# Will this change to a Trainium2 kernel pass its check?

The kernel runs 3 model parts in a row (pythia1b, helium, granmoe) on the 8 cores of one Trainium2 chip. It is written with Tile and Bass and kept as a source tree under src/, which a build step joins into one file. The check builds it, runs it in the instruction-level simulator with the race detector on, and compares the outputs with a reference. The source before the change passes.

## The change

~~~diff
--- a/src/common/vectors.py
+++ b/src/common/vectors.py
@@ -16,16 +16,14 @@
     biases, count, raw = k.small["biases"], k.small["rest"], k.a["bias_raw"]
     for name, column in (("b_q", B_Q), ("b_k", B_K)):
         v = k.ins["pythia1b_" + name].rearrange("(t p) -> p t", p=P)
-        yield biases.mark(k.sp.dma_start(out=raw[:, column : column + 2], in_=v, allow_slow_non_contiguous=True))
+        yield biases.mark(k.act.dma_start(out=raw[:, column : column + 2], in_=v, allow_slow_non_contiguous=True))
     for name, column, width in (("b_v", B_V, 2), ("b_up", B_UP, 8), ("b_o", B_O, 2), ("b_down", B_DOWN, 2)):
         v = k.ins["pythia1b_" + name].rearrange("(p j) -> p j", p=P)
-        yield biases.mark(k.sp.dma_start(out=raw[:, column : column + width], in_=v))
+        yield biases.mark(k.act.dma_start(out=raw[:, column : column + width], in_=v))
     for n, name in enumerate(("cos", "sin")):
-        yield count.mark(k.sp.dma_start(out=k.a["g_trig"][:, n, :], in_=k.ins["granmoe_" + name].broadcast_to([P, 32])))
-    rank = k.sp.partition_id()
-    k.is_root = rank < 1
-    own = k.ins["pythia1b_x"][:, bass.ds(rank * OWN, OWN)].rearrange("(n p) d -> p n d", p=96)
-    yield count.mark(k.sp.dma_start(out=k.a["x_own"], in_=own))
+        yield count.mark(k.act.dma_start(out=k.a["g_trig"][:, n, :], in_=k.ins["granmoe_" + name].broadcast_to([P, 32])))
+    own = k.ins["pythia1b_x"][:, bass.ds(k.act.partition_id() * OWN, OWN)].rearrange("(n p) d -> p n d", p=96)
+    yield count.mark(k.act.dma_start(out=k.a["x_own"], in_=own))
 def spread_gains(k):
     k.bank(3)
     k.hold(k.pe, k.small["gains"].now())
--- a/src/pythia1b/prompt.py
+++ b/src/pythia1b/prompt.py
@@ -5,13 +5,12 @@
 UP_BANKS = (6, 7, 0, 2, 3, 4, 7, 0)
 def front(k):
     k.h_a_ready, k.h_m_ready, k.hid_ready, k.turned = [None] * 16, [None] * 16, {}, []
-    vectors.widen_biases(k)
     k.act.preload_act_table_set("natural_log_exp_and_others")
     warm(k, 44)
     norm.emit(k)
     vectors.spread_gains(k)
     warm(k, 52)
-def projections(k):
+def projections(k, small_loads):
     filled = {}
     for n in spread.ROW_ORDER:
         for pair in range(2):
@@ -19,6 +18,7 @@
     rope.tables(k)
     for pair in range(8):
         spread.evacuate(k, pair, filled[pair])
+        next(small_loads)
         for d in (2 * pair, 2 * pair + 1):
             project.values(k, d)
             if d == 15:
@@ -30,6 +30,8 @@
         if pair < 6:
             for n in spread.ROW_ORDER:
                 filled[pair + 2] = spread.transpose(k, n, pair + 2)
+    list(small_loads)
+    vectors.widen_biases(k)
     k.k_filled = k.done("pe", last)
     project.evacuate(k)
 def attention_and_up(k):
--- a/src/schedule.py
+++ b/src/schedule.py
@@ -19,6 +19,7 @@
         section.finish("w_o w_down", k.down_a_done)
         section.finish("x w_v w_q w_k h_a h_m", k.up_done)
         section.finish("w_gate", k.gate_up_done)
+        k.is_root = k.sp.partition_id() < 1
         store.rows_landed(k, section, "rows_b", "rows_b", exchange.sent(k, "part_h1"))
         section.finish("rows_a", k.piece_a[1])
     store.prompt_rows(k, 1, "rows_b")
@@ -41,14 +42,9 @@
     projections = load.projections(k)
     k.stream.feed(projections[:1], k.loaded["x0"])
     k.stream.feed(projections[1:2], k.loaded["x1"])
-    small = vectors.load_rest(k)
-    for big in projections[2:] + load.up(k):
-        k.stream.feed([big])
-        next(small, None)
-    list(small)
-    k.stream.feed(load.out(k) + g_load.projections(k) + g_load.past(k, "k_past", "k_past"))
+    k.stream.feed(projections[2:] + load.up(k) + load.out(k) + g_load.projections(k) + g_load.past(k, "k_past", "k_past"))
     prompt.front(k)
-    prompt.projections(k)
+    prompt.projections(k, vectors.load_rest(k))
     up = h_load.up_low(k) + h_load.up_high(k)
     k.stream.feed(h_load.gate(k) + up[:1], k.k_filled)
     prompt.attention_and_up(k)
~~~

## Review

The diff moves the small loads of vectors.load_rest from the sp queue to the act queue and moves widen_biases from the start of prompt.front to the end of the pair loop. The first question is what src/common/vectors.py does with biases, rest and bias_raw.

~~~text
$ cat -n src/common/vectors.py | sed -n '1,75p'
1	from concourse import bass
2	from src.common.kit import ALU
3	from src.common.shapes import OWN, P
4	from src.pythia1b.plan import B_DOWN, B_K, B_O, B_OUT, B_Q, B_UP, B_V
5	def load_gains(k):
6	    count = k.small["gains"]
7	    for n, name in enumerate(("g_a", "b_a", "g_m", "b_m")):
8	        v = k.ins["pythia1b_" + name].rearrange("(r c) -> r c", c=1024)
9	        count.mark(k.act.dma_start(out=k.a["rows_ln"][2 * n : 2 * n + 2, :], in_=v))
10	    for row, name in ((0, "helium_g_m"), (8, "granmoe_g_a")):
11	        v = k.ins[name].rearrange("(r c) -> r c", c=OWN)
12	        count.mark(k.act.dma_start(out=k.a["rows_rms"][row : row + v.shape[0], :], in_=v))
13	    for n, name in enumerate(("cos", "sin")):
14	        k.small["trig"].mark(k.act.dma_start(out=k.a["trig_raw"][:, :, n, :], in_=k.ins["pythia1b_" + name].rearrange("(n p) e -> p n e", p=P)))
15	def load_rest(k):
16	    biases, count, raw = k.small["biases"], k.small["rest"], k.a["bias_raw"]
17	    for name, column in (("b_q", B_Q), ("b_k", B_K)):
18	        v = k.ins["pythia1b_" + name].rearrange("(t p) -> p t", p=P)
19	        yield biases.mark(k.sp.dma_start(out=raw[:, column : column + 2], in_=v, allow_slow_non_contiguous=True))
20	    for name, column, width in (("b_v", B_V, 2), ("b_up", B_UP, 8), ("b_o", B_O, 2), ("b_down", B_DOWN, 2)):
21	        v = k.ins["pythia1b_" + name].rearrange("(p j) -> p j", p=P)
22	        yield biases.mark(k.sp.dma_start(out=raw[:, column : column + width], in_=v))
23	    for n, name in enumerate(("cos", "sin")):
24	        yield count.mark(k.sp.dma_start(out=k.a["g_trig"][:, n, :], in_=k.ins["granmoe_" + name].broadcast_to([P, 32])))
25	    rank = k.sp.partition_id()
26	    k.is_root = rank < 1
27	    own = k.ins["pythia1b_x"][:, bass.ds(rank * OWN, OWN)].rearrange("(n p) d -> p n d", p=96)
28	    yield count.mark(k.sp.dma_start(out=k.a["x_own"], in_=own))
29	def spread_gains(k):
30	    k.bank(3)
31	    k.hold(k.pe, k.small["gains"].now())
32	    out, column = k.a.bf16(3, P, 88), 0
33	    for name, rows, lanes in (("rows_ln", 8, 8), ("rows_rms", 12, 2)):
34	        source = k.a[name].rearrange("r (q j) -> r j q", j=lanes)
35	        for j in range(lanes):
36	            first = column + rows * j
37	            last = k.pe.transpose(out[:, first : first + rows], source[:, j, :], k.a["ident"][:rows, :rows])
38	        column += rows * lanes
39	    k.hold(k.act, k.done("pe", last))
40	    for first, width, lanes in ((0, 64, 8), (64, 24, 2)):
41	        sorted_in = k.a["gains"][:, first : first + width].rearrange("p (r j) -> p j r", j=lanes)
42	        last = k.act.copy(sorted_in, out[:, first : first + width].rearrange("p (j r) -> p j r", j=lanes))
43	    k.gains_made = k.done("act", last)
44	    k.release(3, k.gains_made)
45	def widen_biases(k):
46	    raw, wide = k.a["bias_raw"], k.a["bias"]
47	    k.hold(k.pool, k.small["biases"].now())
48	    k.settle("pool", k.pool.tensor_copy(wide[:, :B_OUT], raw[:, :B_OUT]))
49	    total = k.pool.tensor_tensor(wide[:, B_OUT:], wide[:, B_O:B_DOWN], wide[:, B_DOWN:B_OUT], ALU.add)
50	    k.biases_made = k.done("pool", total)
~~~

load_rest has nine yields: six mark biases, three mark rest; eight next steps and one list exhaust it. widen_biases sets k.biases_made, now later in emission. Which lines use biases_made, is_root, x_own, g_trig, bias_raw, the counters rest and biases, or the tile bias?

~~~text
$ grep -rnE 'biases_made|is_root|x_own|g_trig|bias_raw|"rest"|"biases"|"bias"|small\[|small =' src
src/schedule.py:44:    small = vectors.load_rest(k)
src/common/kit.py:15:        self.small = {name: Count(self, "small_" + name, step=16) for name in ("gains", "trig", "biases", "rest")}
src/common/vectors.py:6:    count = k.small["gains"]
src/common/vectors.py:14:        k.small["trig"].mark(k.act.dma_start(out=k.a["trig_raw"][:, :, n, :], in_=k.ins["pythia1b_" + name].rearrange("(n p) e -> p n e", p=P)))
src/common/vectors.py:16:    biases, count, raw = k.small["biases"], k.small["rest"], k.a["bias_raw"]
src/common/vectors.py:24:        yield count.mark(k.sp.dma_start(out=k.a["g_trig"][:, n, :], in_=k.ins["granmoe_" + name].broadcast_to([P, 32])))
src/common/vectors.py:26:    k.is_root = rank < 1
src/common/vectors.py:28:    yield count.mark(k.sp.dma_start(out=k.a["x_own"], in_=own))
src/common/vectors.py:31:    k.hold(k.pe, k.small["gains"].now())
src/common/vectors.py:46:    raw, wide = k.a["bias_raw"], k.a["bias"]
src/common/vectors.py:47:    k.hold(k.pool, k.small["biases"].now())
src/common/vectors.py:50:    k.biases_made = k.done("pool", total)
src/common/store.py:9:    k.sp.dma_start(out=out, in_=k.a[rows], cond=k.is_root)
src/common/store.py:11:    k.sp.dma_start(out=k.outs[1][96 * n : 96 * n + 96, :], in_=k.a[f"rows_h{n}"], cond=k.is_root)
src/pythia1b/mlp.py:18:    out, bias = k.a.f32(bank, P, HALF), k.a["bias"][:, B_UP + f : B_UP + f + 1]
src/pythia1b/project.py:26:    k.hold(k.act, k.q_filled, k.biases_made)
src/pythia1b/project.py:27:    k.hold(k.dve, k.k_filled, k.biases_made)
src/pythia1b/project.py:29:        bias = k.a["bias"][:, B_Q + e : B_Q + e + 1]
src/pythia1b/project.py:32:        bias = k.a["bias"][:, B_K + e : B_K + e + 1]
src/pythia1b/rope.py:6:    k.hold(k.pe, k.small["trig"].now())
src/pythia1b/plan.py:33:    ("x_own", "act", 66176, (96, 4, OWN), BF16, "front", "gate_up"),
src/pythia1b/plan.py:39:    ("bias_raw", "const", 864, (P, 20), BF16, "front", "final"),
src/pythia1b/plan.py:40:    ("bias", "const", 928, (P, 20), F32, "front", "final"),
src/pythia1b/finish.py:8:    k.hold(k.pe, k.small["rest"].now())
src/pythia1b/finish.py:12:            x = k.a["x_own"][:, 2 * half + n, :].rearrange("p (q j) -> p j q", j=2)[:, j, :]
src/pythia1b/finish.py:22:    tmp, bias = k.a["fold_tmp"], k.a["bias"][:, B_OUT + j : B_OUT + j + 1]
src/pythia1b/attend.py:48:    mixed = k.done("act", k.act.activation(k.a["mix_t"][:, e, :], out, ACT.Identity, bias=k.a["bias"][:, B_V + e : B_V + e + 1], scale=1.0))
src/granmoe/plan.py:19:    ("g_trig", "const", 3264, (P, 2, 32), BF16, "front", "final"),
src/granmoe/prepare.py:48:        trig = k.a["g_trig"][:, n, :].unsqueeze(1).unsqueeze(1).broadcast_to([P, TILES, 2, 32])
src/granmoe/prepare.py:61:    k.hold(k.dve, k.gains_made, k.small["rest"].now(), k.loaded["g_wq"], k.loaded["g_wk"], k.loaded["g_wv"])
~~~

Readers are printed: finish.py:8 and prepare.py:61 hold on rest, project.py:26-27 on biases_made. Hazards open: how a hold and a count behave with the pool and act engines, whether q and k evacuation precede widen_biases, and x_own's memory from plan.py:33. The diff names k.done and k.hold; how does kit.py build Count, hold and done?

~~~text
$ cat -n src/common/kit.py | sed -n '1,75p'
1	from concourse import mybir
2	from src.common.order import ENGINES, Bank, Count, Section, hold
3	from src.common.stream import Stream
4	ALU = mybir.AluOpType
5	ACT = mybir.ActivationFunctionType
6	class Kit:
7	    def __init__(self, tc, arena, ins, outs):
8	        self.tc, self.nc, self.a, self.ins, self.outs = tc, tc.nc, arena, ins, outs
9	        self.pe, self.act, self.dve = tc.nc.tensor, tc.nc.scalar, tc.nc.vector
10	        self.pool, self.sp = tc.nc.gpsimd, tc.nc.sync
11	        self.counts = {name: Count(self, "count_" + name) for name in ENGINES}
12	        self.banks = [Bank(b) for b in range(8)]
13	        self.section, self.seen = None, {}
14	        self.stream = Stream(self)
15	        self.small = {name: Count(self, "small_" + name, step=16) for name in ("gains", "trig", "biases", "rest")}
16	        self.loaded, self.ports = {}, {}
17	    def all_counts(self):
18	        return [*self.counts.values(), *self.stream.slots, *self.small.values()]
19	    def open(self, name, ends=("pe", "act", "dve")):
20	        return Section(self, name, ends)
21	    def hold(self, engine, *marks):
22	        hold(self, engine, marks)
23	    def done(self, engine, inst):
24	        return self.counts[engine].mark(inst)
25	    def settle(self, engine, inst):
26	        mark = self.done(engine, inst)
27	        self.hold(getattr(self, engine), mark)
28	        return mark
29	    def now(self, engine):
30	        return self.counts[engine].now()
31	    def bank(self, number):
32	        self.hold(self.pe, *self.banks[number].free)
33	        self.banks[number].free = ()
34	    def release(self, number, *marks):
35	        self.banks[number].free += marks
~~~

The usage list showed the readers but not how Count and done work. Which file defines Count, hold, done, settle and mark?

~~~text
$ grep -rnE 'class |def (hold|done|settle|mark|now|release|bank|feed)|"pool"|k\.pool\.|order' src
src/schedule.py:12:    with k.open("constants", ends=("pool",)):
src/common/kit.py:2:from src.common.order import ENGINES, Bank, Count, Section, hold
src/common/kit.py:6:class Kit:
src/common/kit.py:21:    def hold(self, engine, *marks):
src/common/kit.py:23:    def done(self, engine, inst):
src/common/kit.py:25:    def settle(self, engine, inst):
src/common/kit.py:29:    def now(self, engine):
src/common/kit.py:31:    def bank(self, number):
src/common/kit.py:34:    def release(self, number, *marks):
src/common/arena.py:10:class Buffer:
src/common/arena.py:20:class Arena:
src/common/stream.py:1:from src.common.order import Count
src/common/stream.py:3:class Stream:
src/common/stream.py:14:    def marks(self, name):
src/common/stream.py:16:    def feed(self, loads, *after):
src/common/order.py:2:ENGINES = ("pe", "act", "dve", "pool", "sp")
src/common/order.py:3:class Mark(NamedTuple):
src/common/order.py:7:class Count:
src/common/order.py:10:    def mark(self, inst):
src/common/order.py:14:    def now(self):
src/common/order.py:16:class Bank:
src/common/order.py:19:class Section:
src/common/order.py:63:def hold(k, engine, marks):
src/common/consts.py:17:    return k.pool.affine_select(out=ap, in_=ap, pattern=[[-step, ap.shape[-1]]], base=-shift, channel_multiplier=1, compare_op=OPS.not_equal, fill=value)
src/common/consts.py:20:    k.settle("pool", pool.memset(a["ident"], 0.0))
src/common/consts.py:25:    k.settle("pool", pool.memset(a["causal"], 0.0))
src/common/consts.py:28:    k.settle("pool", pool.memset(a["turn"], 0.0))
src/common/consts.py:29:    k.settle("pool", diagonal(k, a["turn"], 32, -1.0))
src/common/consts.py:30:    k.settle("pool", diagonal(k, a["turn"], -32, 1.0))
src/common/vectors.py:48:    k.settle("pool", k.pool.tensor_copy(wide[:, :B_OUT], raw[:, :B_OUT]))
src/common/vectors.py:49:    total = k.pool.tensor_tensor(wide[:, B_OUT:], wide[:, B_O:B_DOWN], wide[:, B_DOWN:B_OUT], ALU.add)
src/common/vectors.py:50:    k.biases_made = k.done("pool", total)
src/common/exchange.py:3:from src.common.order import Mark
src/common/exchange.py:6:class Port:
src/common/exchange.py:9:        self.total, self.own = 0, k.pool.remote_dma_broadcast_local_sem_inc
src/common/exchange.py:16:    inst = k.pool.remote_dma_broadcast_einops(out, in_, port.arrived, port.sent, **pattern)
src/common/exchange.py:20:    for arm in k.pool.switch_core_id(n=NODE_CORES):
src/common/exchange.py:26:                k.pool.wait_ge(mark.sem, mark.value)
src/common/exchange.py:28:                k.pool.remote_dma(to(rank), source, port.arrived, port.sent, root.pnc, root.rid, mask)
src/common/exchange.py:30:                k.pool.sem_inc(port.arrived, sum(_engines(r) for r in range(CORES)) * len(transfers))
(59 lines in all)
~~~

kit.py:11-15 make the counts with Count and kit.py:21-27 route hold and done into src/common/order.py, named by the imports at kit.py:2. How do mark, now, hold and Section there order waits, what do they wait for, and does any path drop a wait already seen?

~~~text
$ cat -n src/common/order.py | sed -n '1,75p'
1	from typing import NamedTuple
2	ENGINES = ("pe", "act", "dve", "pool", "sp")
3	class Mark(NamedTuple):
4	    sem: object
5	    value: int
6	    section: str | None
7	class Count:
8	    def __init__(self, k, name, step=1):
9	        self.k, self.sem, self.step, self.value = k, k.tc.alloc_semaphore(name), step, 0
10	    def mark(self, inst):
11	        inst.then_inc(self.sem, self.step)
12	        self.value += self.step
13	        return self.now()
14	    def now(self):
15	        return Mark(self.sem, self.value, self.k.section.name)
16	class Bank:
17	    def __init__(self, number):
18	        self.number, self.free = number, ()
19	class Section:
20	    def __init__(self, k, name, ends):
21	        self.k, self.name, self.ends, self.finished = k, name, ends, {}
22	    def finish(self, names, *marks):
23	        for name in names.split():
24	            self.finished[name] = marks
25	    def __enter__(self):
26	        k = self.k
27	        assert k.section is None
28	        k.section, k.seen = self, {}
29	        for count in k.all_counts():
30	            count.value = 0
31	        for bank in k.banks:
32	            bank.free = ()
33	        k.a.touched.clear()
34	        k.loaded.clear()
35	        self.done = {}
36	        k.tc.no_sync_barrier()
37	        self.critical = k.tc.tile_critical(name=self.name, done=self.done)
38	        self.critical.__enter__()
39	        return self
40	    def __exit__(self, kind, value, trace):
41	        k = self.k
42	        if kind is None:
43	            self.list_done()
44	        k.section = None
45	        stop = self.critical.__exit__(kind, value, trace)
46	        if kind is None:
47	            k.tc.no_sync_barrier()
48	        return stop
49	    def list_done(self):
50	        k = self.k
51	        ends = [k.counts[name].now() for name in self.ends if k.counts[name].value]
52	        lists = {(m.sem, m.value): [] for marks in self.finished.values() for m in marks}
53	        free = {f"bank{b.number}": b.free for b in k.banks}
54	        for name in sorted(k.a.touched):
55	            marks = self.finished.get(name) or free.get(name) or ends
56	            for mark in marks:
57	                assert mark.section == self.name, f"{name}: finished at a mark of section {mark.section}"
58	                lists.setdefault((mark.sem, mark.value), []).append(k.a.whole(name))
59	        for c in k.all_counts():
60	            if c.value:
61	                lists.setdefault((c.sem, c.value), [])
62	        self.done.update(lists)
63	def hold(k, engine, marks):
64	    for mark in marks:
65	        if mark is None:
66	            continue
67	        assert mark.section in (None, k.section.name), f"a mark of section {mark.section} is waited for in {k.section.name}"
68	        key = (id(engine), id(mark.sem))
69	        if k.seen.get(key, 0) < mark.value:
70	            engine.wait_ge(mark.sem, mark.value)
71	            k.seen[key] = mark.value
~~~

order.py:63-71 emits a wait_ge only when the value exceeds the last one seen for that engine and semaphore; order.py:14-15 gives now() the count at emission. So rest.now() is complete if all nine marks are emitted before it. Which section encloses load_rest, is_root and the finish calls in schedule.py, and is k.is_root set before its reads?

~~~text
$ cat -n src/schedule.py | sed -n '1,80p'
1	from src.common import consts, exchange, store, vectors
2	from src.common.exchange import arrival
3	from src.common.fold import rows_from_tiles
4	from src.granmoe import body as g_body
5	from src.granmoe import finish as g_finish
6	from src.granmoe import load as g_load
7	from src.granmoe import prepare, project
8	from src.helium import body as h_body
9	from src.helium import load as h_load
10	from src.pythia1b import finish, load, prompt, second
11	def run(k):
12	    with k.open("constants", ends=("pool",)):
13	        consts.emit(k)
14	        prepare.constants(k)
15	    with k.open("stack") as section:
16	        layer_one(k)
17	        layer_two(k)
18	        layer_three(k)
19	        section.finish("w_o w_down", k.down_a_done)
20	        section.finish("x w_v w_q w_k h_a h_m", k.up_done)
21	        section.finish("w_gate", k.gate_up_done)
22	        store.rows_landed(k, section, "rows_b", "rows_b", exchange.sent(k, "part_h1"))
23	        section.finish("rows_a", k.piece_a[1])
24	    store.prompt_rows(k, 1, "rows_b")
25	    with k.open("rows") as section:
26	        store.rows_landed(k, section, "rows_a", "rows_a")
27	    store.prompt_rows(k, 0, "rows_a")
28	    with k.open("final"):
29	        g_finish.fold(k, 1)
30	        exchange.all_sent(k)
31	    store.decoded(k)
32	    for n in range(2):
33	        with k.open(f"last{n}") as section:
34	            store.rows_landed(k, section, f"rows_h{n}", f"rows_h{n}")
35	        store.helium_rows(k, n)
36	def layer_one(k):
37	    x = load.prompt(k)
38	    k.stream.load(k.act, *x[1])
39	    k.stream.feed([x[0], x[2]])
40	    vectors.load_gains(k)
41	    projections = load.projections(k)
42	    k.stream.feed(projections[:1], k.loaded["x0"])
43	    k.stream.feed(projections[1:2], k.loaded["x1"])
44	    small = vectors.load_rest(k)
45	    for big in projections[2:] + load.up(k):
46	        k.stream.feed([big])
47	        next(small, None)
48	    list(small)
49	    k.stream.feed(load.out(k) + g_load.projections(k) + g_load.past(k, "k_past", "k_past"))
50	    prompt.front(k)
51	    prompt.projections(k)
52	    up = h_load.up_low(k) + h_load.up_high(k)
53	    k.stream.feed(h_load.gate(k) + up[:1], k.k_filled)
54	    prompt.attention_and_up(k)
55	    k.hold(k.pool, k.softmax_done)
56	    project.clear(k)
57	    prompt.down_second_half(k)
58	    exchange.scatter_parts(k, "part_b", "send_b", "recv_b", *k.parts_b)
59	    second.turn_keys(k)
60	    exchange.signal(k, "turned", k.keys_read)
61	    k.stream.feed(up[1:2], arrival(k, "part_b"), exchange.sent(k, "part_b"))
62	    prepare.repeat_keys(k)
63	    k.folded_b = finish.fold(k, 1, "b", 4)
64	    exchange.gather(k, "y", exchange.flat(k.a["own_b"]), k.a["recv_y"], k.folded_b, arrival(k, "turned"))
65	    second.up_first_half(k)
66	    k.stream.feed(up[2:] + h_load.down(k), arrival(k, "y"), exchange.sent(k, "y"), k.up_done)
67	    second.down_first_half(k)
68	    exchange.scatter_parts(k, "part_a", "send_a", "recv_a", *k.parts_a)
69	    k.stream.feed(g_load.past(k, "v_past", "v_stage") + g_load.output(k), arrival(k, "part_a"), exchange.sent(k, "part_a"))
70	def layer_two(k):
71	    h_body.gate_and_up(k)
72	    exchange.to_root(k, [exchange.rows_job(k, "rows_b", "piece_b", "rows_b", k.piece_b[1], arrival(k, "part_a"))])
73	    exchange.signal(k, "gated", k.gate_up_done)
74	    h_body.down_first(k)
75	    exchange.gather(k, "x", k.a["send_x"], k.a["recv_x"], k.shared, k.parts_cleared)
76	    h_body.down_lane(k, 0)
77	    exchange.scatter_lane(k, "part_h0", "send_h", 0, "recv_h0", *k.parts_h, arrival(k, "gated"))
78	    k.values_made = [prepare.sort_values(k, engine, lane) for engine, lane in (("dve", 0), ("dve", 1), ("act", 2))]
79	    h_body.down_lane(k, 1)
80	    k.values_made.append(prepare.sort_values(k, "act", 3))
~~~

The open hazards also need the order around the hunk: where widen_biases now lies against project.evacuate, and what runs before each next of the loads. What do the emission order and the marks in prompt.py show?

~~~text
$ cat -n src/pythia1b/prompt.py | sed -n '1,75p'
1	from src.common import vectors
2	from src.common.warm import warm
3	from src.granmoe import prepare
4	from src.pythia1b import attend, mlp, norm, project, rope, spread
5	UP_BANKS = (6, 7, 0, 2, 3, 4, 7, 0)
6	def front(k):
7	    k.h_a_ready, k.h_m_ready, k.hid_ready, k.turned = [None] * 16, [None] * 16, {}, []
8	    vectors.widen_biases(k)
9	    k.act.preload_act_table_set("natural_log_exp_and_others")
10	    warm(k, 44)
11	    norm.emit(k)
12	    vectors.spread_gains(k)
13	    warm(k, 52)
14	def projections(k):
15	    filled = {}
16	    for n in spread.ROW_ORDER:
17	        for pair in range(2):
18	            filled[pair] = spread.transpose(k, n, pair)
19	    rope.tables(k)
20	    for pair in range(8):
21	        spread.evacuate(k, pair, filled[pair])
22	        for d in (2 * pair, 2 * pair + 1):
23	            project.values(k, d)
24	            if d == 15:
25	                k.v_filled = k.done("pe", k.v_last)
26	            last = project.channels(k, "w_q", d, project.Q_BANK)
27	            if d == 15:
28	                k.q_filled = k.done("pe", last)
29	            last = project.channels(k, "w_k", d, project.K_BANK)
30	        if pair < 6:
31	            for n in spread.ROW_ORDER:
32	                filled[pair + 2] = spread.transpose(k, n, pair + 2)
33	    k.k_filled = k.done("pe", last)
34	    project.evacuate(k)
35	def attention_and_up(k):
36	    def up(f):
37	        filled[f] = mlp.up(k, f, 1, UP_BANKS[f])
38	    filled = {}
39	    up(0)
40	    up(1)
41	    swapped = [rope.swap(k, name, bank, made[0]) for name, bank, made in (("q_t", 2, k.q_made), ("k_t", 3, k.k_made))]
42	    for name, bank, mark in (("q_t", 2, swapped[0]), ("k_t", 3, swapped[1])):
43	        k.turned.append(rope.turn(k, name, bank, mark))
44	    up(2)
45	    up(3)
46	    banks = (4, 5, 1)
47	    scored = [attend.scores(k, n, banks[n]) for n in range(3)]
48	    powers = [attend.softmax(k, n, banks[n], scored[n]) for n in range(3)]
49	    divided = [attend.divide(k, n, powers[n]) for n in range(3)]
50	    k.act.preload_act_table_set("gelu_apprx_tanh_and_others")
51	    k.softmax_done = divided[-1]
52	    up(4)
53	    up(5)
54	    for f in range(6):
55	        mlp.gelu(k, f, 1, UP_BANKS[f], filled[f])
56	    copied = [attend.transpose(k, m, (5, 1, 6)[m], divided[-1]) for m in range(3)]
57	    up(6)
58	    up(7)
59	    for e in range(2):
60	        attend.mix(k, e, 2 + e, copied[-1])
61	    for f in (6, 7):
62	        mlp.gelu(k, f, 1, UP_BANKS[f], filled[f])
63	def down_second_half(k):
64	    steps = prepare.fold_weights(k)
65	    for d in range(16):
66	        bank = 4 + d % 4
67	        mlp.keep_part(k, d, "send_b", bank, mlp.down(k, d, 1, bank))
68	        if d > 1:
69	            for _ in range(1 + d % 2):
70	                next(steps, None)
71	    k.parts_b = (k.now("act"), k.now("dve"))
~~~

pythia1b/prompt.py:33-34 and project.py:26-27 keep evacuate after widen_biases; spread.evacuate runs before each small load. Open is the memory: x_own at act 66176 and the const tiles at 864, 928 and 3264 are now written or read later. What else does plan.py place at those bytes in stages front to gate_up?

~~~text
$ cat -n src/pythia1b/plan.py | sed -n '1,75p'
1	from src.common.arena import BF16, F32
2	from src.common.shapes import HALF, OWN, P, T, TILES
3	BUFFERS = [
4	    ("x", "w1", 0, (P, 3, 2048), BF16, "front", "front"),
5	    ("w_v", "w1", 12288, (P, 2, 2048), BF16, "front", "qk"),
6	    ("w_q", "w1", 20480, (P, 2, 2048), BF16, "front", "qk"),
7	    ("w_k", "w1", 28672, (P, 2, 2048), BF16, "front", "qk"),
8	    ("h_a", "w1", 36864, (P, TILES, T), BF16, "front", "qk"),
9	    ("h_m", "w1", 49152, (P, TILES, T), BF16, "front", "up"),
10	    ("w_up", "w2", 0, (P, 2, 8192), BF16, "front", "up"),
11	    ("w_o", "w3", 0, (P, 2, 2048), BF16, "front", "down_a"),
12	    ("w_down", "w3", 8192, (P, 8, 2048), BF16, "front", "down_a"),
13	    ("hid", "act", 0, (P, 8, T), BF16, "attend", "down_a"),
14	    ("q_t", "act", 6144, (P, 2, T), BF16, "qk", "attend"),
15	    ("k_t", "act", 7680, (P, 2, T), BF16, "qk", "attend"),
16	    ("junk", "act", 12288, (P, 2048), BF16, "front", "front"),
17	    ("v_r", "act", 13824, (P, 3, OWN), BF16, "qk", "attend"),
18	    ("probs", "act", 11520, (P, 3, T), BF16, "attend", "attend"),
19	    ("probs_t", "act", 9216, (P, 3, T), BF16, "attend", "attend"),
20	    ("mix_t", "act", 15360, (P, 2, T), BF16, "attend", "down_a"),
21	    ("rope_tab", "act", 16896, (64, 2, T), BF16, "front", "attend"),
22	    ("rope_tmp", "act", 18432, (64, 2, T), F32, "qk", "attend"),
23	    ("send_b", "act", 21504, (P, TILES, HALF), BF16, "down_b", "fold"),
24	    ("recv_b", "act", 27648, (P, 8, 2 * HALF), BF16, "down_b", "fold"),
25	    ("send_a", "act", 6144, (P, TILES, HALF), BF16, "down_a", "gate_up"),
26	    ("recv_a", "act", 33792, (P, 8, 2 * HALF), BF16, "down_b", "gate_up"),
27	    ("own_b", "act", 12288, (P, 2, HALF), BF16, "fold", "hdown"),
28	    ("own_a", "act", 13440, (P, 2, HALF), BF16, "fold", "gate_up"),
29	    ("fold_tmp", "act", 20480, (P, HALF), F32, "fold", "gate_up"),
30	    ("recv_y", "act", 39936, (P, 8, 2 * HALF), BF16, "down_b", "decode"),
31	    ("piece_b", "act", 16896, (96, 2, OWN), BF16, "fold", "gate_up"),
32	    ("piece_a", "act", 17920, (96, 2, OWN), BF16, "fold", "gate_up"),
33	    ("x_own", "act", 66176, (96, 4, OWN), BF16, "front", "gate_up"),
34	    ("rows_b", "w3", 0, (96, 2, 2048), BF16, "fold", "gate_up"),
35	    ("rows_a", "w3", 8192, (96, 2, 2048), BF16, "fold", "gate_up"),
36	    ("gains", "const", 0, (P, 88), F32, "front", "final"),
37	    ("rows_ln", "const", 4096, (8, 1024), BF16, "front", "front"),
38	    ("rows_rms", "const", 6144, (12, OWN), BF16, "front", "front"),
39	    ("bias_raw", "const", 864, (P, 20), BF16, "front", "final"),
40	    ("bias", "const", 928, (P, 20), F32, "front", "final"),
41	    ("stats", "const", 1024, (P, 2, 4, 6), F32, "front", "front"),
42	    ("moments", "const", 1312, (P, 2, 2), F32, "front", "front"),
43	    ("norm_scale", "const", 1344, (P, 3), F32, "front", "front"),
44	    ("act_sums", "const", 1376, (P, 4), F32, "front", "front"),
45	    ("row_max", "const", 1408, (P, 3, 2), F32, "front", "attend"),
46	    ("row_sum", "const", 1440, (P, 3, 2), F32, "front", "attend"),
47	    ("trig_raw", "const", 1472, (P, 3, 2, 32), BF16, "front", "front"),
48	]
49	GAIN_A, BIAS_A, GAIN_M, BIAS_M, GAIN_H, GAIN_G = 0, 16, 32, 48, 64, 80
50	B_Q, B_K, B_V, B_UP, B_O, B_DOWN, B_OUT = 0, 2, 4, 6, 14, 16, 18
~~~

The diff calls partition_id on the act engine instead of sp for x_own, and keeps a second call on sp for is_root. What does lib/concourse show about partition_id, and which engines have it?

~~~text
$ grep -rnE 'def partition_id|partition_id\(|def dma_start|_partition_id' lib/concourse
(library or docs, not printed)
~~~

pythia1b/plan.py:33 and 39-40 keep x_own, bias_raw and bias live from front on, with no neighbour there overlapping; partition_id exists per engine in the stub. Unread are the other plans and the stream. Which tiles of granmoe and helium lie near act 66176 and const 3264, and who else queues on act?

~~~text
$ grep -rnE '^    \("[a-z_0-9]+", "(act|const)", (6[0-9]{4}|5[5-9][0-9]{3}|[0-9]{1,4}),.*|act\.dma_start|partition_id|engine\.dma_start|STAGES|"(pool|sp)"' src
src/schedule.py:12:    with k.open("constants", ends=("pool",)):
src/common/order.py:2:ENGINES = ("pe", "act", "dve", "pool", "sp")
src/common/consts.py:9:    ("ident", "const", 1856, (P, P), BF16, "front", "final"),
src/common/consts.py:10:    ("ones", "const", 2112, (P, P), BF16, "front", "final"),
src/common/consts.py:11:    ("causal", "const", 2368, (P, P), BF16, "front", "final"),
src/common/consts.py:12:    ("turn", "const", 2624, (64, 64), BF16, "front", "final"),
src/common/consts.py:13:    ("eps", "const", 2752, (P, 1), F32, "front", "final"),
src/common/consts.py:14:    ("eps_ln", "const", 2784, (P, 1), F32, "front", "final"),
src/common/consts.py:20:    k.settle("pool", pool.memset(a["ident"], 0.0))
src/common/consts.py:25:    k.settle("pool", pool.memset(a["causal"], 0.0))
src/common/consts.py:28:    k.settle("pool", pool.memset(a["turn"], 0.0))
src/common/consts.py:29:    k.settle("pool", diagonal(k, a["turn"], 32, -1.0))
src/common/consts.py:30:    k.settle("pool", diagonal(k, a["turn"], -32, 1.0))
src/common/vectors.py:9:        count.mark(k.act.dma_start(out=k.a["rows_ln"][2 * n : 2 * n + 2, :], in_=v))
src/common/vectors.py:12:        count.mark(k.act.dma_start(out=k.a["rows_rms"][row : row + v.shape[0], :], in_=v))
src/common/vectors.py:14:        k.small["trig"].mark(k.act.dma_start(out=k.a["trig_raw"][:, :, n, :], in_=k.ins["pythia1b_" + name].rearrange("(n p) e -> p n e", p=P)))
src/common/vectors.py:25:    rank = k.sp.partition_id()
src/common/vectors.py:48:    k.settle("pool", k.pool.tensor_copy(wide[:, :B_OUT], raw[:, :B_OUT]))
src/common/vectors.py:50:    k.biases_made = k.done("pool", total)
src/common/store.py:6:    section.finish(rows, k.done("sp", k.sp.nop()))
src/pythia1b/plan.py:13:    ("hid", "act", 0, (P, 8, T), BF16, "attend", "down_a"),
src/pythia1b/plan.py:14:    ("q_t", "act", 6144, (P, 2, T), BF16, "qk", "attend"),
src/pythia1b/plan.py:15:    ("k_t", "act", 7680, (P, 2, T), BF16, "qk", "attend"),
src/pythia1b/plan.py:19:    ("probs_t", "act", 9216, (P, 3, T), BF16, "attend", "attend"),
src/pythia1b/plan.py:25:    ("send_a", "act", 6144, (P, TILES, HALF), BF16, "down_a", "gate_up"),
src/pythia1b/plan.py:33:    ("x_own", "act", 66176, (96, 4, OWN), BF16, "front", "gate_up"),
src/pythia1b/plan.py:36:    ("gains", "const", 0, (P, 88), F32, "front", "final"),
src/pythia1b/plan.py:37:    ("rows_ln", "const", 4096, (8, 1024), BF16, "front", "front"),
src/pythia1b/plan.py:38:    ("rows_rms", "const", 6144, (12, OWN), BF16, "front", "front"),
src/pythia1b/plan.py:39:    ("bias_raw", "const", 864, (P, 20), BF16, "front", "final"),
src/pythia1b/plan.py:40:    ("bias", "const", 928, (P, 20), F32, "front", "final"),
src/pythia1b/plan.py:41:    ("stats", "const", 1024, (P, 2, 4, 6), F32, "front", "front"),
src/pythia1b/plan.py:42:    ("moments", "const", 1312, (P, 2, 2), F32, "front", "front"),
src/pythia1b/plan.py:43:    ("norm_scale", "const", 1344, (P, 3), F32, "front", "front"),
src/pythia1b/plan.py:44:    ("act_sums", "const", 1376, (P, 4), F32, "front", "front"),
src/pythia1b/plan.py:45:    ("row_max", "const", 1408, (P, 3, 2), F32, "front", "attend"),
src/pythia1b/plan.py:46:    ("row_sum", "const", 1440, (P, 3, 2), F32, "front", "attend"),
src/pythia1b/plan.py:47:    ("trig_raw", "const", 1472, (P, 3, 2, 32), BF16, "front", "front"),
src/granmoe/project.py:10:    k.cleared = k.settle("pool", k.pool.memset(k.a["g_mix"], 0.0))
src/granmoe/plan.py:15:    ("f_q", "act", 57984, (P, TILES, 2, 2 * HEAD), BF16, "front", "decode"),
(61 lines in all)
~~~

kit.py:14 builds the stream, between whose feeds load_rest issued the small loads on sp. Whether any slot count or wait in the stream depended on them is open. Which semaphore does each feed increment, and what does sp hold for before it?

~~~text
$ cat -n src/common/stream.py | sed -n '1,45p'
1	from src.common.order import Count
2	SLOTS = 8
3	class Stream:
4	    def __init__(self, k):
5	        self.k, self.next = k, 0
6	        self.slots = [Count(k, f"stream_{n}", step=16) for n in range(SLOTS)]
7	    def load(self, queue, name, out, in_, *after):
8	        k, slot = self.k, self.slots[self.next % SLOTS]
9	        self.next += 1
10	        k.hold(queue, *after)
11	        if slot.value:
12	            k.hold(queue, slot.now())
13	        k.loaded[name] = slot.mark(queue.dma_start(out=out, in_=in_))
14	    def marks(self, name):
15	        return [mark for part, mark in self.k.loaded.items() if part.rstrip("0123456789") == name]
16	    def feed(self, loads, *after):
17	        for name, out, in_ in loads:
18	            self.load(self.k.sp, name, out, in_, *after)
~~~

The usage list showed holds of act and dve on biases_made at project.py:26-27, ahead of the bias slices at lines 29 and 32. Open is whether the values before that point read a bias or wait for pool. What do the lines of project.py do on each engine?

~~~text
$ cat -n src/pythia1b/project.py | sed -n '1,45p'
1	from src.common.kit import ACT, ALU
2	from src.common.shapes import OWN, P, T, TILES, by_tile
3	from src.pythia1b.config import LANES, ROWS
4	from src.pythia1b.plan import B_K, B_Q
5	Q_BANK, K_BANK = 2, 4
6	def values(k, d):
7	    w = by_tile(k.a["w_v"], LANES)
8	    if d == 0:
9	        k.bank(0)
10	        k.bank(1)
11	    k.hold(k.pe, k.h_a_ready[d], k.loaded[f"w_v{d // 8}"])
12	    pair, single = k.a.f32(0, P, 2, OWN), k.a.f32(1, P, OWN)
13	    for n in range(ROWS):
14	        out = pair[:, n, :] if n < 2 else single
15	        k.v_last = k.pe.matmul(out, k.a["h_a"][:, d, n * P : (n + 1) * P], w[:, d, :], start=d == 0 and n != 1, stop=d == TILES - 1, skip_group_check=True)
16	def channels(k, name, d, bank):
17	    w = by_tile(k.a[name], LANES)
18	    k.hold(k.pe, k.loaded[f"{name}{d // 8}"])
19	    for e in range(2):
20	        if d == 0:
21	            k.bank(bank + e)
22	        last = k.pe.matmul(k.a.f32(bank + e, P, T), w[:, d, e * P : (e + 1) * P], k.a["h_a"][:, d, :], start=d == 0, stop=d == TILES - 1)
23	    return last
24	def evacuate(k):
25	    k.q_made, k.k_made = [None] * 2, [None] * 2
26	    k.hold(k.act, k.q_filled, k.biases_made)
27	    k.hold(k.dve, k.k_filled, k.biases_made)
28	    for e in range(2):
29	        bias = k.a["bias"][:, B_Q + e : B_Q + e + 1]
30	        k.q_made[e] = k.done("act", k.act.activation(k.a["q_t"][:, e, :], k.a.f32(Q_BANK + e, P, T), ACT.Identity, bias=bias, scale=1.0))
31	        k.release(Q_BANK + e, k.q_made[e])
32	        bias = k.a["bias"][:, B_K + e : B_K + e + 1]
33	        k.k_made[e] = k.done("dve", k.dve.tensor_scalar(k.a["k_t"][:, e, :], k.a.f32(K_BANK + e, P, T), bias, None, ALU.add))
34	        k.release(K_BANK + e, k.k_made[e])
35	    k.hold(k.act, k.v_filled)
36	    k.act.copy(k.a["v_r"][:, 0:2, :], k.a.f32(0, P, 2, OWN))
37	    k.v_ready = k.done("act", k.act.copy(k.a["v_r"][:, 2, :], k.a.f32(1, P, OWN)))
38	    k.release(0, k.v_ready)
39	    k.release(1, k.v_ready)
~~~

stream.py:10-12 waits for passed marks and slot counts, and Stream names no small counter. project.py:6-23 reads no bias; lines 26-33 read it behind biases_made. The last grep listing stops at 40 of its 61 lines, at granmoe/plan.py:15 and before the g_trig row at line 19, so the neighbours of g_trig in the granmoe plan stay unread, as do norm, rope, spread and the partition_id stub body. Does the changed kernel pass the check?

## Verdict

1. The change moves nine small DMAs from sp to act, eight of them one behind each spread.evacuate and the ninth after the pair loop, moves widen_biases behind the pair loop, and builds k.is_root late in section stack, before the rows_landed call.
2. Counts: load_rest yields nine times, eight by next and one by list. biases.now() (vectors.py:47) is then 6 x 16 = 96 and rest.now() (finish.py:8, prepare.py:61) is 3 x 16 = 48, the full totals, so no partial wait exists.
3. Lost wait on bias: project.py:26-27 hold act and dve on biases_made before the reads at lines 29-33; widen_biases is still emitted before evacuate. mlp.gelu and attend.mix come later. Lines 6-23 of project.py read no bias.
4. Block: act issues the loads before its hold at project.py:26, and pool waits only for those loads at vectors.py:47. No cycle shows in these lines. stream.py:10-12 waits for passed marks and its own slots, and Stream itself names no small counter.
5. Memory: x_own is live from front to gate_up (plan.py:33), bias_raw and bias to final (lines 39-40), with no overlap in that plan. Neighbours of g_trig in other plans are unread, open, weighed low.
6. is_root is set inside stack before its readers, store.py:9 and 11; prompt_rows is called from schedule.py:24 on.
7. Weightiest: partition_id on act within the section, body unread. The stub gives it to an engine, so it likely builds. Outcome: passes.

Forecast: passes.

## The check

~~~text
tile_stack_pythia1b_helium_granmoe.py: 42 modules, 1441 lines
Relative error of output 0 in the simulator: 4.123e-03
Relative error of output 1 in the simulator: 4.886e-03
Relative error of output 2 in the simulator: 4.886e-03
1 passed
~~~

## What the pass rests on

The verdict run passed with three relative errors under 5e-03. The weightiest order is that widen_biases (vectors.py:45-50) is emitted after the six biases marks, because now() takes the count at emission. What does the check print when widen_biases returns to its old place in front, while the loads stay in the pair loop?

The order in prompt.projections guards the read of bias_raw by pool: widen_biases stands after list(small_loads), so biases.now() is 6 x 16 = 96 at vectors.py:47. Back in front, before any biases mark of section stack, now() has the value 0 and hold at order.py:69 emits no wait. Pool should then copy bias_raw without waiting for the DMAs that act issues behind spread.evacuate, likely before any of them has written a byte, so the read should meet unwritten SBUF.

~~~diff
--- a/src/pythia1b/prompt.py
+++ b/src/pythia1b/prompt.py
@@ -5,6 +5,7 @@
 UP_BANKS = (6, 7, 0, 2, 3, 4, 7, 0)
 def front(k):
     k.h_a_ready, k.h_m_ready, k.hid_ready, k.turned = [None] * 16, [None] * 16, {}, []
+    vectors.widen_biases(k)
     k.act.preload_act_table_set("natural_log_exp_and_others")
     warm(k, 44)
     norm.emit(k)
@@ -31,7 +32,6 @@
             for n in spread.ROW_ORDER:
                 filled[pair + 2] = spread.transpose(k, n, pair + 2)
     list(small_loads)
-    vectors.widen_biases(k)
     k.k_filled = k.done("pe", last)
     project.evacuate(k)
 def attention_and_up(k):
~~~

The build should pass, then the run should stop with a bad read: an uninitialized message for bias_raw at the pool tensor_copy of vectors.py:48. A race report on bias_raw is the less likely form.

~~~text
tile_stack_pythia1b_helium_granmoe.py: 42 modules, 1441 lines
E   concourse.bass_interp.WorkerFailure: Worker process crashed during simulation: 1 (exit code 1), 2 (exit code 1), 3 (exit code 1), 4 (exit code 1), 5 (exit code 1), 6 (exit code 1), 7 (exit code 1), 8 (exit code 1)
E   Worker 1 raised RuntimeError: Attempt to read data for sbuf tensor timed_kernel/bias_raw_203 (id: 29) accessed memory that's uninitialized [len(self.mem_ids) = 106]
E   caused by RuntimeError: in instruction I-205: OpDebugInfo(OpDebugInfoData { op_name: None, tensorizer_id: None, filename: Some("tile_stack_pythia1b_helium_granmoe.py"), lineno: Some(449), bass_funcname: Some("common_vectors__widen_biases"), kernel_name: Some("test_tile_stack_pythia1b_helium_granmoe:timed_kernel"), 
E   (The other workers' errors are in this exception's `raised`, and on stderr.)
1 failed
~~~

## Why

The six marks on biases in vectors.load_rest are emitted before vectors.widen_biases, so biases.now() at src/common/vectors.py:47 is 96 and pool waits for all six DMAs that act issues before copying bias_raw; project.py:26-27 then hold act and dve on biases_made. The changed kernel passed. With only widen_biases moved back in front, ahead of those marks, the run stopped with an uninitialized read of bias_raw in widen_biases. The runs do not isolate the move of the loads to act, the place of x_own or the later k.is_root. In these runs and in the source before the change, the widening held where it was emitted after the biases marks, and failed where it was emitted before them, because Count.now() takes the count at emission.

Read before the verdict: src/common/vectors.py:1-75, src/common/kit.py:1-75, src/common/order.py:1-75, src/schedule.py:1-80, src/pythia1b/prompt.py:1-75, src/pythia1b/plan.py:1-75, src/common/stream.py:1-45, src/pythia1b/project.py:1-45.
